# Will this change to a Trainium2 kernel pass its check?

The kernel runs 3 model parts in a row (loftr, citri, dsdec) on the 8 cores of one Trainium2 chip. It is written with Tile and Bass and kept as a source tree under src/, which a build step joins into one file. The check builds it, runs it in the instruction-level simulator with the race detector on, and compares the outputs with a reference. The source before the change passes.

## The change

~~~diff
--- a/src/citri/plan.py
+++ b/src/citri/plan.py
@@ -1,12 +1,12 @@
 WUP, WDOWN, WSQ, WEX = 4, 6, 7, 8
 DENSE = (
-    "ones10 vc2 diag wup wdown wsq wex vr3 vc3 csb cs turn ub mu2 c2 c2q rs3 gb2 hid2 wq3 wkv wuk lat0 lat1 lat2 lat3 lat4 lat5 rot qs "
+    "ones10 vc2 diag wup wdown wsq wex vr3 vc3 csb cs turn ub mu2 c2 c2q rs3 gb2 hid2 wq3 wkv wuk lat0 lat1 lat2 lat3 lat4 lat5 lat5 rot qs "
     "qpad whose "
 )
 PAIR = (
     "ident gb2 h3p hidp psend wup wdown wgate wupg wuk wukT lat0 lat1 latT "
 )
 DOWN = (
-    "ones5 ident y0o vc2 hid2 precv wdown yT ysum ysb wsq lat2 lat3 lat4 latT "
+    "ident y0o vc2 hid2 precv wdown yT ysum ysb wsq lat2 lat3 lat4 lat5 latT "
 )
 
--- a/src/dsdec/plan.py
+++ b/src/dsdec/plan.py
@@ -1,6 +1,6 @@
 WQ, WUK, LAT, ROT, WGATE, WUV, WO, WUP, WDOWN = 9, 10, 11, 17, 18, 19, 23, 24, 25
 GATE = (
-    "ident ones5 eps e2r sq sqb vc2 gl wex yT y0o y1T y1r x3f x3 x3q xg vc3 r3 r3c ones10 wq3 wkv qn qr turn wukT lat5 latT rot rotT wgate "
+    "ident ones5 eps e2r sq sqb vc2 gl wex yT y0o y1T y1r x3f x3 x3q xg vc3 r3 r3c ones10 wq3 wkv qn qr turn wukT rot rotT wgate "
 )
 ATTEND = (
     "ones5 ident eps qall qpad kvall latn lsq gc krt turn latT rotT P smx PT whose pn PTn lat0 lat1 lat2 lat3 lat4 lat5 ctxT wuv0 wuv1 wuv2 "
--- a/src/schedule.py
+++ b/src/schedule.py
@@ -95,8 +95,7 @@
     with section(k, "down", "01234567", plan2.DOWN, ("gate", 3, a.e2s[:])):
         n = down.own(k, n)
         n = gate.squeeze(k, n, k.mark.gate)
-        n = cache.latents(k, n, 2, ((3, 4, 0), (5, 6, 0), (1, 2, 0)))
-        consts.warm(k, 7, 16)
+        n = cache.latents(k, n, 2, ((3, 4, 0), (5, 6, 0), (1, 2, 0), (7, 4, 2)))
         close(k, n, "down")
     return n
 def third(k, n):
@@ -114,7 +113,6 @@
         for sem, value in ((k.act, q.act), (k.dve, q.dve), (k.mark.qs, 2)):
             k.nc.tensor.wait_ge(sem, value)
         n = d = out2.rest(k, n)
-        n = cache.latents(k, n, 5, ((2, 5, 0),))
         n = cache.rotary(k, n, (7, 3, 4))
         n = out2.turn(k, n, o.pool, d.dve)
         close(k, n, "gate")
~~~

## Review

The diff moves one cache.latents step from the section of third into the section down of src/schedule.py, deletes consts.warm(k, 7, 16), and edits the tile lists DENSE, DOWN and GATE. This look reads around both hunks: what stands before and after the moved step?

~~~text
$ cat -n src/schedule.py | sed -n '60,135p'
60	        load3.latent(k)
61	        n = c = conv.run(k, n)
62	        n = r = out.turn(k, n)
63	        n = vectors.blank(k, n)
64	        n = norm2.run(k, n, c.pe)
65	        k.nc.vector.wait_ge(k.dve, n.dve)
66	        k.nc.vector.nop().then_inc(k.mark.h3, 1)
67	        n = up.run(k, n, True)
68	        n = out.copy(k, n, r.pe)
69	        k.nc.vector.wait_ge(k.dve, n.dve)
70	        k.nc.vector.nop().then_inc(k.mark.y0r, 1)
71	        stream.run(k, plan3.WQ, load3.second(k))
72	        close(k, n, "dense")
73	    k.tc.no_sync_barrier()
74	    return n
75	def half(k, n):
76	    a = k.a
77	    pair.norm(k)
78	    with solo(k, "rows0", k.y0[:, :], a.y0r[:]):
79	        rows.send(k, out.places(k, k.y0), k.far.y0, k.sent.y0)
80	        k.nc.gpsimd.nop().then_inc(k.mark.rows0, 1)
81	    k.tc.no_sync_barrier()
82	    with section(k, "pair", "01234567", plan2.PAIR):
83	        n = vectors.pads(k, n)
84	        n = cache.keys(k, n, 4)
85	        n = cache.latents(k, n, 0, ((5, 6, 0), (7, 4, 0)))
86	        n = up.run(k, n, False)
87	        n = down.partial(k, n)
88	        close(k, n, "pair")
89	    k.tc.no_sync_barrier()
90	    pair.parts(k, n)
91	    with solo(k, "y0", k.y0[:, :], k.a.y0r[:]):
92	        rows.keep(k, out.places(k, k.y0), k.own.y0)
93	        rows.landed(k, k.y0, k.far.y0, 3, (k.own.y0, 48), k.mark.y0)
94	    rows.store(k, k.y0, k.outs[0])
95	    with section(k, "down", "01234567", plan2.DOWN, ("gate", 3, a.e2s[:])):
96	        n = down.own(k, n)
97	        n = gate.squeeze(k, n, k.mark.gate)
98	        n = cache.latents(k, n, 2, ((3, 4, 0), (5, 6, 0), (1, 2, 0)))
99	        consts.warm(k, 7, 16)
100	        close(k, n, "down")
101	    return n
102	def third(k, n):
103	    a = k.a
104	    with section(k, "gate", "01234567", plan3.GATE, ("kvs", 1, a.kvs[:]), ("qs", 2, a.qs[:])):
105	        stream.behind(k, 2)
106	        stream.run(k, plan3.WGATE, load3.third(k))
107	        n = gate.excite(k, n)
108	        n = o = out2.own(k, n)
109	        consts.warm(k, 0, 22)
110	        n = gate.forward(k, n)
111	        n = query3.norm(k, n)
112	        n = q = query3.project(k, n, k.mark.kvs)
113	        n = query3.absorb(k, n, k.mark.qs)
114	        for sem, value in ((k.act, q.act), (k.dve, q.dve), (k.mark.qs, 2)):
115	            k.nc.tensor.wait_ge(sem, value)
116	        n = d = out2.rest(k, n)
117	        n = cache.latents(k, n, 5, ((2, 5, 0),))
118	        n = cache.rotary(k, n, (7, 3, 4))
119	        n = out2.turn(k, n, o.pool, d.dve)
120	        close(k, n, "gate")
121	    return n
122	def fourth(k, n):
123	    with section(k, "attend", "01234567", plan3.ATTEND, ("mixs", 1, k.a.mixs[:])):
124	        stream.behind(k, 3)
125	        stream.run(k, plan3.WUV, load3.fourth(k))
126	        n = p = scores.pack(k, n)
127	        n = final.blank(k, n)
128	        k.nc.tensor.wait_ge(k.act, p.act)
129	        k.nc.tensor.wait_ge(k.dve, p.dve)
130	        n = a = scores.scores(k, n, 0, 1)
131	        n = b = scores.scores(k, n, 1, 1)
132	        n = latent.run(k, n)
133	        k.nc.tensor.wait_ge(k.dve, n.dve)
134	        n = c = scores.scores(k, n, 0, 0)
135	        n = d = scores.scores(k, n, 1, 0)
~~~

Lines 95-100 and 104-119 show latents called with index 2 and three bank triples in down, and with index 5 and (2, 5, 0) after out2.rest in gate. The triples look likely to name PSUM banks. This grep follows the diff's names: where are latents, warm, lat5 and latT defined, placed and used?

~~~text
$ grep -rnE 'def latents|latents\(|def warm|warm\(|lat5|latT|cache\.|ones5|y0o' src
src/citri/norm.py:11:    consts.warm(k, 2, 8)
src/citri/norm.py:15:    consts.warm(k, 6, 24)
src/citri/norm.py:20:    consts.warm(k, 6, 18)
src/citri/gate.py:9:    nc.gpsimd.tensor_copy(a.e2s[:, 48:72].rearrange("p (b c) -> p b c", b=4), a.y0o[:, :, NEXT]).then_inc(mark, 1)
src/citri/plan.py:3:    "ones10 vc2 diag wup wdown wsq wex vr3 vc3 csb cs turn ub mu2 c2 c2q rs3 gb2 hid2 wq3 wkv wuk lat0 lat1 lat2 lat3 lat4 lat5 rot qs "
src/citri/plan.py:7:    "ident gb2 h3p hidp psend wup wdown wgate wupg wuk wukT lat0 lat1 latT "
src/citri/plan.py:10:    "ones5 ident y0o vc2 hid2 precv wdown yT ysum ysb wsq lat2 lat3 lat4 latT "
src/citri/conv.py:19:        nc.gpsimd.tensor_copy(a.y0o[:, :, at:at + m], a.y0c[:, :, first:first + m]).then_inc(k.pool, 1)
src/citri/out.py:8:    pool.tensor_tensor(a.y1T[:, 0:4, :], a.y1T[:, 0:4, :], a.y0o[:, :, 0:128], OP.add).then_inc(k.pool, 1)
src/citri/out.py:13:        k.nc.vector.scalar_tensor_tensor(a.y1T[:, b, :], a.yT[:, b, :], a.gl[:, 2, b:b + 1], a.y0o[:, b % 4, 0:128], OP.mult, OP.add).then_inc(k.dve, 1)
src/schedule.py:23:        consts.warm(k, 3, 60)
src/schedule.py:38:        consts.warm(k, 3, 24)
src/schedule.py:84:        n = cache.keys(k, n, 4)
src/schedule.py:85:        n = cache.latents(k, n, 0, ((5, 6, 0), (7, 4, 0)))
src/schedule.py:98:        n = cache.latents(k, n, 2, ((3, 4, 0), (5, 6, 0), (1, 2, 0)))
src/schedule.py:99:        consts.warm(k, 7, 16)
src/schedule.py:109:        consts.warm(k, 0, 22)
src/schedule.py:117:        n = cache.latents(k, n, 5, ((2, 5, 0),))
src/schedule.py:118:        n = cache.rotary(k, n, (7, 3, 4))
src/schedule.py:150:        consts.warm(k, 3, 24)
src/schedule.py:172:        consts.warm(k, 3, 32)
src/schedule.py:181:        consts.warm(k, 6, 24)
src/schedule.py:192:        consts.warm(k, 1, 30)
src/common/arena.py:14:    ("ident", [128, 128], BF), ("ones5", [128, 128], BF), ("ones10", [128, 128], BF), ("ones11", [128, 128], BF),
src/common/arena.py:26:KEEP = [("y0c", [128, 4, 182], BF), ("y0o", [128, 4, 160], BF), ("y0r", [128, 2, 512], BF)]
src/common/arena.py:55:DIAGB = [("latT", [128, 6, 4, 513], BF)]
src/common/consts.py:8:    for t, v in ((a.ones5[:], 1 / 512), (a.brow[:], 0.0), (a.e0[:], 0.0)):
src/common/consts.py:21:def warm(k, bank, count):
src/common/consts.py:23:        k.nc.tensor.matmul(k.a.f32(bank)[:, 0:128], k.a.ones5[:], k.a.ones5[:], start=True, stop=True)
src/loftr/norm.py:42:    consts.warm(k, 3, 12)
src/loftr/norm.py:44:    consts.warm(k, 3, 14)
src/loftr/mlp.py:14:    consts.warm(k, 1, 6)
src/loftr/mlp.py:17:    n = norms.mean(k, n, a.ones5[:], 7, NP, [a.x1b[:, b, :] for b in range(4)], a.mu1[:])
src/loftr/mlp.py:18:    consts.warm(k, 1, 16)
src/loftr/mlp.py:21:    n = norms.deviation(k, n, a.ones5[:], 0, NP, [(a.c1q[:, b, :], n.act - 1 + b // 2) for b in range(4)], a.eps[:, 0:1], a.rs2[:])
src/loftr/mlp.py:22:    consts.warm(k, 1, 16)
src/loftr/plan.py:3:    "ident ones5 ones10 ones11 e0 eps edge x vr1 vr1b brow vc1 xh st1 mv1 rs1 hT neg ek kk vv qT sn sd wk wv wq wo vr2 vr2b vc2 gl vr3 "
src/loftr/plan.py:7:    "ident e0 eps edge sall sn sd qT neg mixT x brow wo x1b ones5 mu1 c1 c1q rs2 h2 gb1 vc1 wmup hid1 wmdown y0c y0o "
src/loftr/out.py:7:        transposes.turn(k, 4 + t, ((a.y0o[:, b, t * 128:t * 128 + m], b * 128) for b in range(4))).then_inc(k.pe, 1)
src/dsdec/latent.py:22:    nc.vector.tensor_copy(a.latT[:, :, :, NEW], a.bf(0)[:, 0:24].rearrange("p (c b) -> p b c", c=4)).then_inc(k.dve, 1)
(48 lines in all)
~~~

The grep listed a.ones5 inside warm at src/common/consts.py line 23, and latents called with start 0, 2 and 5, but its definition did not show among those lines. The path src/dsdec holds latent.py and plan.py. This look opens src/dsdec/cache.py, named by the cache.latents call: which tile, bank, engine and counters does each triple drive?

~~~text
$ cat -n src/dsdec/cache.py | sed -n '1,60p'
1	from src.common import stream
2	from src.dsdec.plan import LAT, ROT, WUK
3	from src.common import transposes
4	def keys(k, n, bank):
5	    nc, a = k.nc, k.a
6	    stream.wait(nc.tensor, k, WUK)
7	    transposes.turn(k, bank, ((a.wuk[:, c, h, :], h * 512 + c * 128) for h in range(2) for c in range(4))).then_inc(k.pe, 1)
8	    nc.vector.wait_ge(k.pe, n.pe + 1)
9	    nc.vector.tensor_copy(a.wukT[:].rearrange("p h c -> p (h c)"), a.bf(bank)).then_inc(k.dve, 1)
10	    return n._replace(pe=n.pe + 1, dve=n.dve + 1)
11	def latents(k, n, first, banks):
12	    nc, a = k.nc, k.a
13	    for i, (*pair, left) in enumerate(banks):
14	        b = first + i
15	        for h in range(2):
16	            bank = a.bf(pair[h])
17	            nc.tensor.wait_ge(*((k.dve, n.dve + left) if h else (k.act, n.act + left)))
18	            if h == 0:
19	                stream.wait(nc.tensor, k, LAT + b)
20	            cols = [slice(128 * (2 * h + c), 128 * (2 * h + c) + 128) for c in range(2)]
21	            transposes.turn(k, pair[h], ((a.lat[b][:, j, cols[c]], c * 512 + j * 128) for c in range(2) for j in range(4))).then_inc(k.pe, 1)
22	            engine, copy, sem = ((nc.scalar, nc.scalar.copy, k.act), (nc.vector, nc.vector.tensor_copy, k.dve))[h]
23	            engine.wait_ge(k.pe, n.pe + 2 * i + h + 1)
24	            src = bank.rearrange("p (c s) -> p c s", c=2)
25	            for s, at in ((0, 0), (1, 257)):
26	                copy(a.latT[:, b, 2 * h:2 * h + 2, at:at + 256], src[:, :, s * 256:s * 256 + 256]).then_inc(sem, 1)
27	    m = len(banks)
28	    return n._replace(pe=n.pe + 2 * m, act=n.act + 2 * m, dve=n.dve + 2 * m)
29	def rotary(k, n, banks):
30	    nc, a = k.nc, k.a
31	    stream.wait(nc.tensor, k, ROT)
32	    for i in range(3):
33	        bank = a.bf(banks[i])
34	        transposes.turn(k, banks[i], ((a.rot[:, 2 * i + b, j, :], b * 512 + j * 128) for b in range(2) for j in range(4))).then_inc(k.pe, 1)
35	        engine, copy, sem = ((nc.scalar, nc.scalar.copy, k.act) if i == 1 else (nc.vector, nc.vector.tensor_copy, k.dve))
36	        engine.wait_ge(k.pe, n.pe + i + 1)
37	        src = bank[0:64, :].rearrange("p (b s) -> p b s", b=2)
38	        for s, at in ((0, 0), (1, 257)):
39	            copy(a.rotT[:, 2 * i:2 * i + 2, at:at + 256], src[:, :, s * 256:s * 256 + 256]).then_inc(sem, 1)
40	    return n._replace(pe=n.pe + 3, act=n.act + 2, dve=n.dve + 4)
~~~

Lines 17-26 of src/dsdec/cache.py show the fourth triple waits for two more copies on both counters, which covers banks 3 and 4 of triple zero; rotary (lines 29-39) has no wait on k.act or k.dve before writing its banks. Line 19 waits on stream LAT+b. From that line and load3 in src/schedule.py: where are stream and load functions?

~~~text
$ grep -rnE 'def (wait|behind|run|second|third|fourth|section|close|solo|latent|rest|own|squeeze|project|absorb|norm|forward|excite|turn)\(|a\.lat\b|import stream|load3' src
src/citri/down.py:4:from src.common import stream
src/citri/down.py:19:def own(k, n):
src/citri/norm.py:4:def run(k, n, pe):
src/citri/gate.py:6:def squeeze(k, n, mark):
src/citri/gate.py:23:def excite(k, n):
src/citri/gate.py:41:def forward(k, n):
src/citri/conv.py:22:def run(k, n):
src/citri/up.py:4:from src.common import stream
src/citri/up.py:7:def run(k, n, own):
src/citri/load.py:2:def second(k, o):
src/citri/out.py:2:def own(k, n):
src/citri/out.py:10:def rest(k, n):
src/citri/out.py:15:def turn(k, n, pool, dve):
src/citri/pair.py:4:def norm(k):
src/schedule.py:11:from src.dsdec import load as load3
src/schedule.py:41:def second(k, n):
src/schedule.py:60:        load3.latent(k)
src/schedule.py:71:        stream.run(k, plan3.WQ, load3.second(k))
src/schedule.py:102:def third(k, n):
src/schedule.py:106:        stream.run(k, plan3.WGATE, load3.third(k))
src/schedule.py:122:def fourth(k, n):
src/schedule.py:125:        stream.run(k, plan3.WUV, load3.fourth(k))
src/schedule.py:153:def run(k):
src/schedule.py:178:        stream.run(k, plan3.WDOWN, load3.sixth(k))
src/common/sections.py:2:def section(k, name, banks, names, *ready):
src/common/sections.py:5:def solo(k, mark, *tensors):
src/common/sections.py:7:def close(k, n, name):
src/common/stream.py:2:def run(k, first, loads):
src/common/stream.py:12:def wait(engine, k, i):
src/common/stream.py:18:def behind(k, i):
src/common/consts.py:40:def turn(k, n, rows, count, bank, out):
src/common/transposes.py:1:def turn(k, bank, pieces):
src/loftr/norm.py:52:def second(k, n):
src/loftr/query.py:1:from src.common import stream
src/loftr/query.py:6:def project(k, n):
src/loftr/kv.py:5:def project(k, n, t, h):
src/loftr/mlp.py:6:def norm(k, n):
src/loftr/out.py:3:def turn(k, n):
src/loftr/oproj.py:1:from src.common import stream
src/loftr/oproj.py:4:def run(k, n):
(57 lines in all)
~~~

The grep listed own at src/citri/down.py line 19, squeeze and excite in src/citri/gate.py, rest in src/citri/out.py, section in src/common/sections.py. It did not show the queue of lat5. From line 97 of src/schedule.py, this look opens src/citri/gate.py: which banks and counters do squeeze, excite and forward leave to latents in down and to rotary in gate?

~~~text
$ cat -n src/citri/gate.py | sed -n '1,60p'
1	from src.citri.config import NEXT, VEC
2	from src.citri.plan import WEX, WSQ
3	from src.common import exchange, stream
4	from src.common.ops import AF, AX, OP, spread
5	from src.common.gemm import product
6	def squeeze(k, n, mark):
7	    nc, a = k.nc, k.a
8	    nc.gpsimd.wait_ge(k.pool, n.pool)
9	    nc.gpsimd.tensor_copy(a.e2s[:, 48:72].rearrange("p (b c) -> p b c", b=4), a.y0o[:, :, NEXT]).then_inc(mark, 1)
10	    nc.gpsimd.wait_ge(k.dve, n.dve)
11	    nc.gpsimd.tensor_copy(a.e2s[:, 0:48].rearrange("p (b c) -> p b c", b=8), a.yT[:, :, NEXT]).then_inc(mark, 1)
12	    nc.vector.wait_ge(k.dve, n.dve)
13	    nc.vector.tensor_copy(a.ysb[:], a.ysum[:]).then_inc(k.dve, 1)
14	    stream.wait(nc.tensor, k, WSQ)
15	    nc.tensor.wait_ge(k.dve, n.dve + 1)
16	    out = a.f32(0)[:, 0:1]
17	    product(k, out, ((a.wsq[:, i, :], a.ysb[:, i:i + 1]) for i in range(8))).then_inc(k.pe, 1)
18	    nc.vector.wait_ge(k.pe, n.pe + 1)
19	    nc.vector.tensor_copy(a.e2s[:, 72:73], out).then_inc(mark, 1)
20	    return n._replace(pe=n.pe + 1, dve=n.dve + 1)
21	def gather(k):
22	    exchange.broadcast(k.tc, (k.a.e2r[:], k.a.e2s[:], exchange.GATHER))
23	def excite(k, n):
24	    nc, a = k.nc, k.a
25	    nc.vector.tensor_reduce(a.sq[:, 0:1], a.e2r[:, :, 72], AX.X, OP.add).then_inc(k.dve, 1)
26	    nc.scalar.wait_ge(k.dve, n.dve + 1)
27	    nc.scalar.activation(out=a.sqb[:], in_=a.sq[:, 0:1], func=AF.Relu, scale=1 / 1024, bias=a.vc2[:, VEC["b_sq"]:VEC["b_sq"] + 1]).then_inc(k.act, 1)
28	    stream.wait(nc.tensor, k, WEX)
29	    nc.tensor.wait_ge(k.act, n.act + 1)
30	    for o in range(8):
31	        ins = nc.tensor.matmul(a.f32(1)[:, o:o + 1], a.wex[:, o * 128:o * 128 + 128], a.sqb[:], start=True, stop=True)
32	    ins.then_inc(k.pe, 1)
33	    nc.vector.wait_ge(k.pe, n.pe + 1)
34	    nc.vector.tensor_tensor(a.gl[:, 1, :], a.f32(1)[:, 0:8], a.vc2[:, VEC["b_ex"]:VEC["b_ex"] + 8], OP.add).then_inc(k.dve, 1)
35	    nc.scalar.wait_ge(k.dve, n.dve + 2)
36	    nc.scalar.activation(out=a.gl[:, 1, :], in_=a.gl[:, 1, :], func=AF.Tanh, scale=0.5).then_inc(k.act, 1)
37	    nc.scalar.preload_act_table_set("natural_log_exp_and_others")
38	    nc.vector.wait_ge(k.act, n.act + 2)
39	    nc.vector.scalar_tensor_tensor(a.gl[:, 2, :], a.gl[:, 1, :], 1.0, a.gl[:, 0, :], OP.add, OP.mult).then_inc(k.dve, 1)
40	    return n._replace(pe=n.pe + 1, act=n.act + 2, dve=n.dve + 3)
41	def forward(k, n):
42	    nc, a = k.nc, k.a
43	    y = a.e2r[:, :, 0:48].rearrange("p r (b c) -> p b r c", b=8)
44	    x = a.e2r[:, :, 48:72].rearrange("p r (b c) -> p b r c", b=4)
45	    t = a.x3f[:].rearrange("p b (r c) -> p b r c", r=8)
46	    out = a.x3[:].rearrange("p b (r c) -> p b r c", r=8)
47	    nc.vector.wait_ge(k.dve, n.dve)
48	    nc.vector.tensor_tensor(t, y, spread(spread(a.gl[:, 2, :], 2, 8), 3, 6), OP.mult).then_inc(k.dve, 1)
49	    nc.vector.wait_ge(k.dve, n.dve + 1)
50	    for h in range(2):
51	        nc.vector.tensor_tensor(out[:, 4 * h:4 * h + 4], t[:, 4 * h:4 * h + 4], x, OP.add).then_inc(k.dve, 1)
52	    return n._replace(dve=n.dve + 3)
~~~

The grep before also listed section at src/common/sections.py line 2 and close at line 7; it did not tell what a tile name in DENSE, DOWN or GATE does. This look reads that file: how does a section turn its names, with lat5 now twice in DENSE, into waits, and what does close require?

~~~text
$ cat -n src/common/sections.py | sed -n '1,40p'
1	CLOSERS = 4
2	def section(k, name, banks, names, *ready):
3	    done = {(getattr(k.fin, name), CLOSERS): k.a.pick(names, banks)} | {(getattr(k.mark, m), value): [tensor] for m, value, tensor in ready}
4	    return k.tc.tile_critical(name=name, done=done)
5	def solo(k, mark, *tensors):
6	    return k.tc.tile_critical(name=mark, done={(getattr(k.mark, mark), 1): list(tensors)})
7	def close(k, n, name):
8	    for engine, sem, count in ((k.nc.tensor, k.pe, n.pe), (k.nc.scalar, k.act, n.act), (k.nc.vector, k.dve, n.dve), (k.nc.gpsimd, k.pool, n.pool)):
9	        engine.wait_ge(sem, count)
10	        engine.nop().then_inc(getattr(k.fin, name), 1)
~~~

Sections lines 2-3 map the names through k.a.pick into the done mapping, and close waits for each engine's count; gate.py line 16 shows squeeze writing bank 0. This look follows pick from sections.py line 3 into src/common/arena.py, printed by the first grep: does pick accept a name twice, and where do lat5, latT and ones5 lie in memory?

~~~text
$ cat -n src/common/arena.py | sed -n '10,89p'
10	        out[name] = (base, shape, dtype)
11	        base += -(-size // 32) * 32
12	    return out, base
13	CONST = [
14	    ("ident", [128, 128], BF), ("ones5", [128, 128], BF), ("ones10", [128, 128], BF), ("ones11", [128, 128], BF),
15	    ("e0", [128, 182], BF), ("edge", [128, 4], F32), ("eps", [128, 2], F32), ("brow", [128, 4, 512], BF),
16	    ("vr1", [8, 128], BF), ("vr1b", [20, 128], BF), ("vc1", [128, 28], F32), ("vr2", [88, 128], BF), ("vr2b", [57, 128], BF), ("vc2", [128, 145], F32),
17	    ("vr3", [32, 128], BF), ("vc3", [128, 32], F32), ("turn", [64, 64], BF), ("gc", [6, 512], BF), ("whose", [96, 2, 6], BF), ("cs", [64, 2], F32), ("csb", [64, 2], BF),
18	]
19	ACT1 = [
20	    ("x", [128, 2, 512], BF), ("xh", [128, 2, 512], BF), ("st1", [128, 2, 6], F32), ("mv1", [128, 2, 2], F32), ("rs1", [128, 2], F32),
21	    ("hT", [128, 4, 182], BF), ("neg", [128, 2, 512], F32), ("ek", [128, 2, 512], BF), ("kk", [128, 2, 512], BF), ("vv", [128, 2, 4, 129], BF),
22	    ("ssend", [128, 4, 65], BF), ("sall", [128, 8, 260], BF), ("sn", [128, 4, 128], BF), ("sd", [128, 4, 128], BF),
23	    ("qT", [128, 4, 182], BF), ("mixT", [128, 4, 182], BF), ("x1b", [128, 4, 182], BF), ("c1", [128, 4, 182], BF), ("c1q", [128, 4, 182], BF),
24	    ("mu1", [128, 182], F32), ("rs2", [128, 182], F32), ("h2", [128, 4, 183], BF), ("gb1", [128, 8], F32), ("hid1", [128, 8, 182], BF),
25	]
26	KEEP = [("y0c", [128, 4, 182], BF), ("y0o", [128, 4, 160], BF), ("y0r", [128, 2, 512], BF)]
27	ACT2 = [
28	    ("ub", [128, 8, 128], BF), ("c2", [128, 8, 128], BF), ("c2q", [128, 8, 128], BF), ("mu2", [128, 128], F32), ("rs3", [128, 128], F32), ("h3", [128, 8, 129], BF), ("gb2", [128, 8], F32), ("h3p", [128, 8, 129], BF),
29	    ("hid2", [128, 8, 128], BF), ("hidp", [128, 8, 128], BF), ("precv", [128, 8, 128], BF), ("yT", [128, 8, 128], BF), ("ysum", [128, 8], F32), ("ysb", [128, 8], BF),
30	    ("e2s", [128, 73], BF), ("e2r", [128, 8, 73], BF), ("sq", [128, 4], F32), ("sqb", [128, 1], BF), ("gl", [128, 3, 8], F32),
31	    ("y1T", [128, 8, 128], BF), ("y1r", [128, 1024], BF),
32	]
33	ACT3 = [
34	    ("x3f", [128, 8, 48], F32), ("x3", [128, 8, 48], BF), ("x3q", [128, 8, 48], BF), ("xg", [128, 16, 48], BF), ("r3", [128, 48], F32), ("r3c", [48, 1], F32),
35	    ("qn", [128, 2, 48], BF), ("qr", [64, 2, 48], BF), ("qs", [128, 8, 10, 6], BF), ("qall", [128, 8, 10, 6], BF), ("qpad", [128, 5, 6, 32], BF),
36	    ("kvs", [48, 72], BF), ("kvall", [6, 8, 72], BF), ("latn", [6, 576], BF), ("lsq", [6, 4], F32), ("krt", [64, 6], BF),
37	    ("P", [96, 2, 513], BF), ("smx", [96, 2, 8], F32), ("PT", [128, 2, 4, 96], BF), ("pn", [96, 2, 6], BF), ("PTn", [6, 2, 96], BF), ("ctxT", [128, 4, 96], BF),
38	    ("y2T", [128, 16, 48], BF), *((f"y2r{q}", [48, 512], BF) for q in range(4)), ("rotT", [64, 6, 513], BF),
39	]
40	PSEND = [("psend", [128, 8, 128], BF)]
41	ACT3B = [
42	    ("mixs", [128, 16, 6], BF), ("mixall", [128, 8, 96], BF), ("os", [128, 2, 48], BF), ("oall", [128, 8, 96], BF),
43	    ("xn", [128, 16, 48], F32), ("xnq", [128, 16, 48], BF), ("xg2", [128, 16, 48], BF), ("r4", [128, 48], F32),
44	    ("gt", [128, 3, 48], F32), ("tt", [128, 3, 48], F32), ("ut", [128, 3, 48], F32), ("hid3", [128, 3, 48], BF), ("fs", [128, 96], BF),
45	]
46	W1 = [("wk", [128, 4, 512], BF), ("wv", [128, 4, 512], BF), ("wq", [128, 4, 512], BF), ("wo", [128, 4, 512], BF)]
47	W1B = [("wdown", [128, 8, 1024], BF)]
48	W1C = [("wo3", [128, 16, 256], BF), ("hidall", [128, 8, 144], BF), ("fall", [128, 8, 96], BF)]
49	W2 = [("wmup", [128, 4, 1024], BF), ("wmdown", [128, 8, 512], BF)]
50	W2B = [("wgate", [128, 16, 384], BF)]
51	W3 = [("wup", [128, 8, 1024], BF)]
52	W3B = [(f"wuv{b}", [128, 2048], BF) for b in range(4)]
53	W4 = [("wupg", [128, 16, 384], BF)]
54	DIAG = [("diag", [128, 8, 11, 128], BF)]
55	DIAGB = [("latT", [128, 6, 4, 513], BF)]
56	OWN = [("wq3", [128, 16, 384], BF), ("wsq", [128, 8, 128], BF), ("wex", [128, 1024], BF), *((f"lat{b}", [128, 4, 512], BF) for b in range(6)), ("rot", [128, 6, 4, 64], BF),
57	       ("wkv", [128, 16, 72], BF), ("wuk", [128, 4, 2, 128], BF), ("wukT", [128, 2, 512], BF)]
58	LATE = [("wdown3", [128, 24, 256], BF)]
59	def plan():
60	    spots, marks = {}, {}
61	    def put(mark, base, items, room=None):
62	        got, end = lay(base, *items)
63	        assert room is None or end <= base + room, (mark, end - base, room)
64	        spots.update(got)
65	        marks[mark] = end
66	        return end
67	    a = put("const", BASE, CONST)
68	    b = max(put("act1", a, ACT1), put("act3", a, ACT3))
69	    put("psend", a, PSEND)
70	    c = put("keep", b, KEEP)
71	    d = put("act2", c, ACT2)
72	    put("act3b", c, ACT3B, 12832)
73	    e = put("w1", d, W1)
74	    put("w1b", d, W1B, e - d)
75	    put("w1c", d, W1C, e - d)
76	    f = put("w2", e, W2)
77	    put("w2b", e, W2B, f - e)
78	    h = put("w3", f, W3)
79	    put("w3b", f, W3B, h - f)
80	    f = put("w4", h, W4)
81	    g = max(put("diag", f, DIAG), put("diagb", f, DIAGB))
82	    put("own", g, OWN)
83	    put("late", g, LATE, 12288)
84	    return spots, marks
85	class Arena:
86	    def __init__(self, nc):
87	        spots, marks = plan()
88	        0 and print({k: v - BASE for k, v in marks.items()}, "room", END - BASE)
89	        self.slab = nc.alloc_sbuf_tensor("slab", [128, (END - BASE) // 2 - 64], BF)
~~~

Arena lines 55-60 and 81-83 place diag and latT at one base, with lat0 to lat5 separate tiles behind them, and wdown3 from base g with room 12288; the body of pick was not among those lines. From rest and turn at src/schedule.py lines 116-119: which banks do src/citri/out.py's own, rest and turn use, and what do they await?

~~~text
$ cat -n src/citri/out.py | sed -n '1,50p'
1	from src.common.ops import OP
2	def own(k, n):
3	    pool, a = k.nc.gpsimd, k.a
4	    pool.wait_ge(k.dve, n.dve)
5	    for b in range(4):
6	        pool.tensor_scalar(a.y1T[:, b, :], a.yT[:, b, :], a.gl[:, 2, b:b + 1], None, OP.mult).then_inc(k.pool, 1)
7	    pool.wait_ge(k.pool, n.pool + 4)
8	    pool.tensor_tensor(a.y1T[:, 0:4, :], a.y1T[:, 0:4, :], a.y0o[:, :, 0:128], OP.add).then_inc(k.pool, 1)
9	    return n._replace(pool=n.pool + 5)
10	def rest(k, n):
11	    a = k.a
12	    for b in range(4, 8):
13	        k.nc.vector.scalar_tensor_tensor(a.y1T[:, b, :], a.yT[:, b, :], a.gl[:, 2, b:b + 1], a.y0o[:, b % 4, 0:128], OP.mult, OP.add).then_inc(k.dve, 1)
14	    return n._replace(dve=n.dve + 4)
15	def turn(k, n, pool, dve):
16	    nc, a = k.nc, k.a
17	    for b in range(8):
18	        nc.tensor.wait_ge(*((k.pool, pool) if b < 4 else (k.dve, dve - 7 + b)))
19	        ins = nc.tensor.transpose(a.bf(1)[:, b * 128:b * 128 + 128], a.y1T[:, b, :], a.ident[:])
20	    ins.then_inc(k.pe, 1)
21	    nc.scalar.wait_ge(k.pe, n.pe + 1)
22	    nc.scalar.copy(a.y1r[:], a.bf(1)).then_inc(k.act, 1)
23	    return n._replace(pe=n.pe + 1, act=n.act + 1)
24	def places(k, every):
25	    return [[(every[96 + 116 * r:212 + 116 * r, :], k.a.y1r[0:116, :]), (every[12 * r:12 * r + 12, :], k.a.y1r[116:128, :])] for r in range(8)]
~~~

The hazards named so far: rotary writes banks 7, 3 and 4 after losing the waits of cache.py line 17; the fourth triple reuses banks 7 and 4; its stream wait may stall. From down.own at src/schedule.py line 96: which banks does src/citri/down.py use and which readers must finish before the triples write?

~~~text
$ cat -n src/citri/down.py | sed -n '1,50p'
1	from src.citri.config import VEC
2	from src.citri.pair import HALF
3	from src.citri.plan import WDOWN
4	from src.common import stream
5	from src.common.gemm import block, product
6	from src.common.ops import OP
7	def partial(k, n):
8	    nc, a = k.nc, k.a
9	    nc.tensor.wait_ge(k.dve, n.dve)
10	    stream.wait(nc.tensor, k, WDOWN)
11	    for o in range(8):
12	        out = a.f32(4 + o % 4)[:, 0:128]
13	        if o >= 4:
14	            nc.tensor.wait_ge(k.act, n.act + o - 3)
15	        product(k, out, ((block(a.wdown, i, o), a.hidp[:, i, :], *[(k.act, n.act - 7 + i)] * (o == 0)) for i in range(8))).then_inc(k.pe, 1)
16	        nc.scalar.wait_ge(k.pe, n.pe + o + 1)
17	        nc.scalar.copy(a.psend[:, o, :], out).then_inc(k.act, 1)
18	    return n._replace(pe=n.pe + 8, act=n.act + 8)
19	def own(k, n):
20	    nc, a = k.nc, k.a
21	    for o in range(8):
22	        out = a.f32(o)[:, 0:128]
23	        product(k, out, ((block(a.wdown, i, o), a.hid2[:, i, :]) for i in range(8))).then_inc(k.pe, 1)
24	    nc.vector.wait_ge(k.pair.parts, HALF)
25	    for o in range(8):
26	        nc.vector.wait_ge(k.pe, n.pe + o + 1)
27	        bias = a.vc2[:, VEC["b_down"] + o:VEC["b_down"] + o + 1]
28	        nc.vector.scalar_tensor_tensor(a.yT[:, o, :], a.f32(o)[:, 0:128], bias, a.precv[:, o, :], OP.add, OP.add, accum_out=a.ysum[:, o:o + 1]).then_inc(k.dve, 1)
29	    return n._replace(pe=n.pe + 8, dve=n.dve + 8)
~~~

Rotary's banks 7, 3 and 4 depend on what query3.norm, project and absorb leave behind before src/schedule.py lines 114-115. This grep follows query3 from line 111 into src/dsdec: which file holds those functions, which PSUM banks do its lines name, and which waits and increments surround them?

~~~text
$ grep -rnE '^def |f32\(|bf\(|wait_ge|wait\(|then_inc|product\(|_replace|transposes|norms\.|consts\.' src/dsdec/query.py
6:def norm(k, n):
8:    nc.scalar.wait_ge(k.dve, n.dve)
9:    nc.scalar.activation(out=a.x3q[:], in_=a.x3[:], func=AF.Square).then_inc(k.act, 1)
10:    nc.vector.wait_ge(k.dve, n.dve)
13:        nc.vector.tensor_tensor(a.xg[:, 8 * i:8 * i + 8, :], a.x3[:], spread(g, 2, 48), OP.mult).then_inc(k.dve, 1)
14:    nc.tensor.wait_ge(k.act, n.act + 1)
15:    product(k, a.f32(2)[:, 0:48], ((a.ones10[:], a.x3q[:, b, :]) for b in range(8))).then_inc(k.pe, 1)
16:    product(k, a.f32(3)[0:48, 0:1], ((a.x3q[:, b, :], a.ones10[:, 0:1]) for b in range(8))).then_inc(k.pe, 1)
17:    for i, (out, src, m) in enumerate(((a.r3[:], a.f32(2)[:, 0:48], 128), (a.r3c[:], a.f32(3)[0:48, 0:1], 48))):
18:        nc.scalar.wait_ge(k.pe, n.pe + i + 1)
19:        nc.scalar.activation(out=out, in_=src, func=AF.Ln, bias=a.eps[:m, 1:2]).then_inc(k.act, 1)
20:        nc.scalar.wait_ge(k.act, n.act + 2 * i + 2)
21:        nc.scalar.activation(out=out, in_=out, func=AF.Exp, scale=-0.5).then_inc(k.act, 1)
22:    return n._replace(pe=n.pe + 2, act=n.act + 5, dve=n.dve + 2)
23:def project(k, n, mark):
25:    q, r, kv = a.f32(4)[:, 0:96], a.f32(5)[0:64, 0:96], a.f32(6)[0:48, 0:72]
26:    stream.wait(nc.tensor, k, WQ)
29:            ins = product(k, out[:, h * 48:h * 48 + 48], ((a.wq3[:, i, h * 192 + at:h * 192 + at + m], a.xg[:, i, :], *[(k.dve, n.dve - 1 + i // 8)] * (i % 8 == 0)) for i in range(16)))
30:        ins.then_inc(k.pe, 1)
31:    nc.tensor.wait_ge(k.small.latent, 16)
32:    product(k, kv, ((a.xg[:, i, :], a.wkv[:, i, :]) for i in range(16))).then_inc(k.pe, 1)
33:    nc.vector.wait_ge(k.act, n.act - 2)
35:        nc.vector.wait_ge(k.pe, n.pe + i + 1)
36:        nc.vector.tensor_tensor(out[:], src.rearrange("p (h t) -> p h t", h=2), spread(a.r3[0:m, :], 1, 2), OP.mult).then_inc(k.dve, 1)
37:    nc.scalar.wait_ge(k.act, n.act)
38:    nc.scalar.wait_ge(k.pe, n.pe + 3)
39:    nc.scalar.activation(out=a.kvs[:], in_=kv, func=AF.Copy, scale=a.r3c[:, 0:1]).then_inc(mark, 1)
40:    return n._replace(pe=n.pe + 3, dve=n.dve + 2)
41:def absorb(k, n, mark):
43:    nc.tensor.wait_ge(k.dve, n.dve - 1)
47:            ins = nc.tensor.matmul(a.f32(7)[:, at:at + 48], a.wukT[:, h, c * 128:c * 128 + 128], a.qn[:, h, :], start=True, stop=True)
48:    ins.then_inc(k.pe, 1)
49:    nc.tensor.wait_ge(k.dve, n.dve)
50:    nc.tensor.matmul(a.f32(0)[0:64, 0:96], a.turn[:], a.qr[:].rearrange("p h t -> p (h t)"), start=True, stop=True).then_inc(k.pe, 1)
51:    nc.scalar.wait_ge(k.pe, n.pe + 1)
53:    nc.scalar.copy(qs[:, 0:8], a.f32(7)[:, 0:384].rearrange("p (i s b) -> p i s b", i=8, s=8)).then_inc(mark, 1)
54:    nc.vector.wait_ge(k.pe, n.pe + 2)
55:    nc.vector.tensor_copy(qs[0:64, 8:10], a.f32(0)[0:64, 0:96].rearrange("p (i s b) -> p i s b", i=2, s=8)).then_inc(mark, 1)
56:    return n._replace(pe=n.pe + 2)
57:def scatter(k):
~~~

query.py and schedule.py lines 114-115 show the reads of banks 3, 4 and 7 awaited before rotary (q.act, q.dve, qs 2); out.py line 19 uses bank 1. Down.py line 28 frees all eight banks by dve, which gate.py line 15 awaits. From stream.wait at cache.py line 19, still open is lat5's load: what do src/common/stream.py's run, wait and behind count and await?

~~~text
$ cat -n src/common/stream.py | sed -n '1,40p'
1	from src.common.kernel import RING
2	def run(k, first, loads):
3	    sp = k.nc.sync
4	    for i, (out, src, credits) in enumerate(loads, first):
5	        if i >= RING:
6	            sp.wait_ge(k.ring[i % RING], 16 * (i // RING))
7	        for sem, value in credits:
8	            sp.wait_ge(sem, value)
9	        sp.dma_start(out=out, in_=src).then_inc(k.ring[i % RING], 16)
10	def landed(k, i):
11	    return k.ring[i % RING], 16 * (i // RING + 1)
12	def wait(engine, k, i):
13	    engine.wait_ge(*landed(k, i))
14	def release(k):
15	    k.tc.no_sync_barrier()
16	    k.nc.gpsimd.nop().then_inc(k.go, 1)
17	    k.tc.no_sync_barrier()
18	def behind(k, i):
19	    k.nc.sync.wait_ge(k.go, i)
~~~

Arena's read ended before pick, and no load list printed so far shows the lat5 load or its credits. From sections.py line 3 and src/schedule.py lines 71, 106 and 125, this grep looks for both: does pick collapse a repeated name such as lat5 in DENSE, and in which load list is lat5 issued?

~~~text
$ grep -rnE 'def pick|return .*(names|bank|tiles|split)|for (name|n|x|t) in|names|split\(|lat\{|\.lat\[|"lat|a\.lat\b|a\.rot\b|a\.wuk\b|stream\.run|stream\.behind|def (second|third|latent)\(' src
src/citri/load.py:2:def second(k, o):
src/main.py:6:    columns = {"dsdec_" + n: (None, CORES) for n in ("w_q", "w_kv", "w_o", "w_gate", "w_up", "w_down")}
src/schedule.py:41:def second(k, n):
src/schedule.py:45:        stream.behind(k, 1)
src/schedule.py:57:        stream.run(k, plan1.WMUP, load.weights(k, "w_mup", "w_mdown"))
src/schedule.py:58:        stream.run(k, plan2.WUP, load2.second(k, o.pe))
src/schedule.py:71:        stream.run(k, plan3.WQ, load3.second(k))
src/schedule.py:102:def third(k, n):
src/schedule.py:105:        stream.behind(k, 2)
src/schedule.py:106:        stream.run(k, plan3.WGATE, load3.third(k))
src/schedule.py:124:        stream.behind(k, 3)
src/schedule.py:125:        stream.run(k, plan3.WUV, load3.fourth(k))
src/schedule.py:141:        for t in range(2):
src/schedule.py:146:        for t in range(2):
src/schedule.py:177:        stream.behind(k, 4)
src/schedule.py:178:        stream.run(k, plan3.WDOWN, load3.sixth(k))
src/common/arena.py:8:        for n in shape[1:]:
src/common/arena.py:36:    ("kvs", [48, 72], BF), ("kvall", [6, 8, 72], BF), ("latn", [6, 576], BF), ("lsq", [6, 4], F32), ("krt", [64, 6], BF),
src/common/arena.py:55:DIAGB = [("latT", [128, 6, 4, 513], BF)]
src/common/arena.py:56:OWN = [("wq3", [128, 16, 384], BF), ("wsq", [128, 8, 128], BF), ("wex", [128, 1024], BF), *((f"lat{b}", [128, 4, 512], BF) for b in range(6)), ("rot", [128, 6, 4, 64], BF),
src/common/arena.py:83:    put("late", g, LATE, 12288)
src/common/arena.py:92:        self.lat, self.wuv = [getattr(self, f"lat{b}") for b in range(6)], [getattr(self, f"wuv{b}") for b in range(4)]
src/common/arena.py:95:    def pick(self, names, banks):
src/common/arena.py:96:        return [getattr(self, n)[:] for n in names.split()] + [self.bank[int(b)][:] for b in banks]
src/common/arena.py:98:        return self.bank[i][:]
src/common/arena.py:100:        return self.bank[i][:].bitcast(BF)
src/common/sections.py:2:def section(k, name, banks, names, *ready):
src/common/sections.py:3:    done = {(getattr(k.fin, name), CLOSERS): k.a.pick(names, banks)} | {(getattr(k.mark, m), value): [tensor] for m, value, tensor in ready}
src/common/kernel.py:14:        def sems(kind, names, **options):
src/common/kernel.py:15:            return SimpleNamespace(**{n: tc.alloc_semaphore(f"{kind}_{n}", **options) for n in names.split()})
src/common/kernel.py:18:        self.pe, self.act, self.dve, self.pool = (tc.alloc_semaphore(f"at_{n}") for n in Counts._fields)
src/loftr/norm.py:52:def second(k, n):
src/loftr/load.py:6:def weights(k, *names):
src/loftr/load.py:8:    return [(tiles[name][:], k.ins["loftr_" + name].rearrange("(b p) c -> p b c", p=128), ()) for name in names]
src/loftr/load.py:31:    stream.run(k, WQ, weights(k, "w_q", "w_o"))
src/build.py:4:The walk starts at src/main.py. In the joined file each module's top-level names get the module's path as a prefix, so two
src/build.py:6:module's names by string (globals(), getattr on a module), assignments to another module's names.
src/build.py:31:            out |= {(a.asname or a.name).split(".")[0] for a in n.names}
src/build.py:33:            todo += [x for x in ast.walk(n) if isinstance(x, ast.NamedExpr)]
src/build.py:48:        self.names, self.modules, self.drop, self.edits, self.strong, self.futures = {}, {}, [], [], set(), []
(87 lines in all)
~~~

The last look showed that pick (arena.py lines 95-96) keeps a repeated name, so DENSE hands lat5 twice to tile_critical; the order and credits of the lat5 load in load3.second were not shown. Stream lines 2-13 order each ring slot by a landed count. Open: the library's handling of a duplicate and the credit of that load. Does the changed kernel pass?

## Verdict

1. The change transposes lat5 in down as triple (7, 4, 2) instead of in gate, drops warm there, and edits the name lists.
2. Banks in down: own writes banks 0 to 7 and DVE reads them with dve counts (down.py 21-28). Squeeze makes PE wait for n.dve + 1 (gate.py 12-16), so bank 7 is free. Bank 4 was reused by triple zero; left = 2 waits for its two DVE copies (cache.py 17, 25-26). Closed.
3. Banks in gate: rotary has no wait on k.act or k.dve before it writes its banks. Schedule.py 114-115 awaits q.act, q.dve and qs 2, which cover bank 3 (query.py 16-21), bank 4 (25, 33-36) and bank 7 (47-53). Closed. The output turn uses bank 1 and waits for o.pool and d.dve, unchanged (out.py 15-23).
4. Counts: latents adds 2m to the PE, ACT and DVE counts, so m = 4 fits the close. Closed.
5. Names: DOWN gains lat5 and keeps latT; ATTEND lists both. Ones5 leaves with warm; own, squeeze and latents do not read it. Closed.
6. Ring: line 13 waits for load LAT + 5 = 16; WGATE = 18 starts third, so load 16 likely belongs to second, issued before down. Its credits were not read: open, likely harmless.
7. DENSE repeats lat5, which pick keeps. Library handling was not read: open. This risk weighs most, and a repeated dependency likely adds nothing. The kernel likely passes.

Forecast: passes.

## The check

~~~text
tile_stack_loftr_citri_dsdec.py: 49 modules, 1558 lines
Relative error of output 0 in the simulator: 2.718e-03
Relative error of output 1 in the simulator: 3.253e-03
Relative error of output 2 in the simulator: 4.538e-03
1 passed
~~~

## What the pass rests on

The check passed with relative errors of 2.718e-03, 3.253e-03 and 4.538e-03, so the repeated lat5 and the stream order did no harm. The new triple (7, 4, 2) in down reuses bank 4 of triple zero, guarded by left = 2 at cache.py line 17. With left = 0, does any other wait still order PE's second write to bank 4?

In down, triple zero transposes into bank 4 and DVE copies it to latT with two increments of k.dve. Triple three transposes lat5 into bank 4 again. Its left = 2 makes PE wait for k.dve n.dve + 2, so both copies have read the bank. With left = 0 PE waits for n.dve, a count already met before triple zero; the waits of triples one and two are for n.act and n.dve as well, and the stream waits cover loads. Nothing then orders PE's write after DVE's read of bank 4: a data race.

~~~diff
--- a/src/schedule.py
+++ b/src/schedule.py
@@ -95,7 +95,7 @@
     with section(k, "down", "01234567", plan2.DOWN, ("gate", 3, a.e2s[:])):
         n = down.own(k, n)
         n = gate.squeeze(k, n, k.mark.gate)
-        n = cache.latents(k, n, 2, ((3, 4, 0), (5, 6, 0), (1, 2, 0), (7, 4, 2)))
+        n = cache.latents(k, n, 2, ((3, 4, 0), (5, 6, 0), (1, 2, 0), (7, 4, 0)))
         close(k, n, "down")
     return n
 def third(k, n):
~~~

Data race: the race detector should raise RaceCondition in the run, on bank 4 in PSUM, between a PE transpose of triple three and a DVE copy of triple zero at cache.py line 26.

~~~text
tile_stack_loftr_citri_dsdec.py: 49 modules, 1558 lines
E   concourse.bass_interp.WorkerRaceCondition: Worker process crashed during simulation: 2 (exit code 1), 3 (exit code 1), 4 (exit code 1), 5 (exit code 1), 6 (exit code 1), 7 (exit code 1)
E   Worker 2 raised bass_rust.PsumBankConflict: PSUM bank conflict (core 1): PE WRITE(bank4) and the earlier DVE READ(bank4) both use PSUM bank 4, partitions 0-31, and nothing orders them: the earlier instruction is DVE instruction #107 and engine PE is only synchronized with DVE instructions through #104. Two engines may not access one 2048-byte PSUM bank within the same 32-partition quadrant at the same time, reads included and whether or not their bytes overlap (here partitions 0-127 on DVE and 0-127 on PE): the bank is one single-ported RAM per partition and the hardware does not arbitrate. On trn2 the NEFF runs to completion and NRT reports TRAINIUM_NC_ERROR_TYPE_PSUM_COLLISION (NRT_EXEC_COMPLETED_WITH_ERR, code 1004), a colliding read can return corrupted data and a colliding Activation or DVE write is mostly dropped; measured for every pairing of a PE write, an Activation read or write and a DVE read or write in one block, clean across quadrants and across banks. Order the two with a semaphore wait, or put them on different banks. (neuron-cc's scheduler fences such pairs, in a
E   Prior Instruction I-3330 : DVE TensorCopy out=[dt.bfloat16@timed_kernel/latT_223_set+5387:[[12312, 128], [513, 2], [1, 256]]] in=[dt.bfloat16@bank4_set+256:[[1024, 128], [512, 2], [1, 256]]]  update:S[at_dve]++1 layer=timed_kernel
E   Current Instruction I-3395 :  PE Matmult wait:S[at_dve]>=102 out=[dt.bfloat16@bank4_set:[[1024, 128], [1, 128]]] in=[dt.bfloat16@timed_kernel/ident_94_set:[[128, 128], [1, 128]], dt.bfloat16@timed_kernel/lat5_232_set+256:[[2048, 128], [1, 128]]] start_tensor_calc=True stop_tensor_calc=True is_transpose=True tile_size=(128, 128) tile_position=(0, 0)  layer=timed_kernel
E   Prior READ AP: PhysicalAccessPattern(ap=[[1024, 128], [512, 2], [1, 256]], offset=256, dtype=dt.bfloat16, dynamic_ap_info=None, memref='bank4', memsetref='bank4_set', shape_register=None, bass_ap=None)
E   Current WRITE AP: PhysicalAccessPattern(ap=[[1024, 128], [1, 128]], offset=0, dtype=dt.bfloat16, dynamic_ap_info=None, memref='bank4', memsetref='bank4_set', shape_register=None, bass_ap=None)
E   Prior Instruction Traceback:
E     File "test_sim_stack_loftr_citri_dsdec.py", line 1161, in test_tile_stack_loftr_citri_dsdec
E       _rtest()
E     File "test_sim_stack_loftr_citri_dsdec.py", line 867, in test_tile_stack_loftr_citri_dsdec
E       _ret = tile_stack_loftr_citri_dsdec_kernel(tc, ins, outs)
E     File "src/main.py:9, in tile_stack_loftr_citri_dsdec_kernel
E       schedule__run(common_kernel__Kernel(tc, ins, outs))
E     File "src/schedule.py:156, in schedule__run
E       n = schedule__half(k, n)
E     File "src/schedule.py:98, in schedule__half
E       n = dsdec_cache__latents(k, n, 2, ((3, 4, 0), (5, 6, 0), (1, 2, 0), (7, 4, 0)))
E     File "src/dsdec/cache.py:26, in dsdec_cache__latents
E       copy(a.latT[:, b, 2 * h:2 * h + 2, at:at + 256], src[:, :, s * 256:s * 256 + 256]).then_inc(sem, 1)
E   Current Instruction Traceback:
E     File "test_sim_stack_loftr_citri_dsdec.py", line 1161, in test_tile_stack_loftr_citri_dsdec
E       _rtest()
E     File "test_sim_stack_loftr_citri_dsdec.py", line 867, in test_tile_stack_loftr_citri_dsdec
E       _ret = tile_stack_loftr_citri_dsdec_kernel(tc, ins, outs)
E     File "src/main.py:9, in tile_stack_loftr_citri_dsdec_kernel
E       schedule__run(common_kernel__Kernel(tc, ins, outs))
E     File "src/schedule.py:156, in schedule__run
E       n = schedule__half(k, n)
E     File "src/schedule.py:98, in schedule__half
E       n = dsdec_cache__latents(k, n, 2, ((3, 4, 0), (5, 6, 0), (1, 2, 0), (7, 4, 0)))
E     File "src/dsdec/cache.py:21, in dsdec_cache__latents
E       common_transposes__turn(k, pair[h], ((a.lat[b][:, j, cols[c]], c * 512 + j * 128) for c in range(2) for j in range(4))).then_inc(k.pe, 1)
E     File "src/common/transposes.py:4, in common_transposes__turn
E       ins = k.nc.tensor.transpose(k.a.bf(bank)[0:m, at:at + n], src, k.a.ident[0:n, 0:n])
E   (The other workers' errors are in this exception's `raised`, and on stderr.)
1 failed
~~~

## Why

In down, latents in src/dsdec/cache.py uses bank 4 twice: triple zero transposes lat2 there, triple three lat5. With left at 2, PE's second use waits for k.dve at n.dve + 2, after both DVE copies of triple zero, and the changed kernel passed. With left at 0 the run failed on bank 4, between the second of those copies and PE's write for lat5. No run isolates the rotary banks, the lat5 load or the repeated name in DENSE.

The try's forecast slipped in kind: it named a data race, but worker 2 raised PsumBankConflict.

In these runs, reusing a bank within one latents call held with a wait for the earlier copies and failed with a count from before them; in the passing versions, triples wholly on banks new to the call held with left at 0.

Read before the verdict: src/schedule.py:60-135, src/dsdec/cache.py:1-60, src/citri/gate.py:1-60, src/common/sections.py:1-40, src/common/arena.py:10-89, src/citri/out.py:1-50, src/citri/down.py:1-50, src/common/stream.py:1-40.
